# Will this change to a Trainium2 kernel pass its check?

The kernel runs 3 model parts in a row (falcon, hunyuan, whisper) on the 8 cores of one Trainium2 chip. It is written with Tile and Bass and kept as a source tree under src/, which a build step joins into one file. The check builds it, runs it in the instruction-level simulator with the race detector on, and compares the outputs with a reference. The source before the change passes.

## The change

~~~diff
--- a/src/common/exchange.py
+++ b/src/common/exchange.py
@@ -1,4 +1,6 @@
-from src.common.types import GROUPS
+from concourse.replica_groups import get_hbm_peer
+from src.common.types import ENG, GROUPS
+SLOTS = 128
 class Exchange:
     def __init__(self, env):
         self.env, self.tc = env, env.tc
@@ -13,4 +15,16 @@
         self.run([(out, in_, {"repeat": pattern})], stream)
     def all_to_all(self, out, in_, pattern="R p S f -> S p R f", stream=None):
         self.run([(out, in_, {"rearrange": pattern})], stream)
+    def swap_pair(self, moves, stream=None):
+        outs = [out for out, _ in moves]
+        with self.tc.collective(replica_groups=GROUPS, shared_outs=outs, sems=1, stream=stream) as cc:
+            engines = set()
+            for arm in self.tc.SwitchCoreId([ENG.Pool], n=SLOTS):
+                peer = get_hbm_peer(arm.pa)
+                for out, in_ in moves:
+                    cc.remote_dma(out, in_, remote_sem=cc.sems[0], pid=peer.peer_pid, routing_id=peer.peer_routing_id,
+                                  dma_engine_mask=peer.peer_dma_mask)
+                engines.add(peer.peer_dma_mask.bit_count())
+            cc.wait_inc(cc.sems[0], engines.pop() * len(moves), acquire=outs)
+            assert not engines
 
--- a/src/falcon/stages.py
+++ b/src/falcon/stages.py
@@ -18,17 +18,19 @@
         env, plan, ins = self.env, self.plan, self.env.ins
         span = plan.rest.again()
         n1 = Norm1(env, span)
-        xs = [n1.fetch(i) for i in range(2)]
-        env.stream.pump("f_wk1")
-        xs.append(n1.fetch(2))
-        env.stream.pump("f_wv1")
-        xs += [n1.fetch(i) for i in range(3, 5)]
         cols = self.cols = columns(env, "f_vec", [
             ("g_a", ins["falcon_g_a"], 128), ("b_a", ins["falcon_b_a"], 128), ("b_q", ins["falcon_b_q"], 128),
             ("b_k", ins["falcon_b_k"], 128), ("b_up", ins["falcon_b_up"], 128)], plan.small, span, 7)
         cols["b_q8"] = env.tile("f_bq8", [128, 2], F32, plan.small)[:]
         env.nc.vector.tensor_scalar_mul(cols["b_q8"], cols["b_q"], qkv.SCALE)
+        xs = [n1.fetch(0)]
+        env.stream.pump("f_wq0")
+        xs.append(n1.fetch(1))
+        env.stream.pump("f_wk1")
+        xs.append(n1.fetch(2))
         bv = row(env, "f_bv", ins["falcon_b_v"], plan.small)
+        env.stream.pump("f_wv1")
+        xs += [n1.fetch(i) for i in range(3, 5)]
         constant_rows(env, plan, span.sub(10 * 1024 + 128))
         h_at = [span.take(KD * 256 * 2) for _ in range(2)]
         for g, (i0, n) in enumerate(GROUPS):
--- a/src/hunyuan/ffn.py
+++ b/src/hunyuan/ffn.py
@@ -3,8 +3,8 @@
 from src.common.types import ALU, BF, F32
 from src.hunyuan.config import CHUNKS, D, KD, MH
 class Part:
-    def __init__(self, env, name, n, x, gate, y, stream):
-        self.env, self.name, self.n, self.x, self.gate, self.y, self.stream = env, name, n, x, gate, y, stream
+    def __init__(self, env, name, n, x, gate, y):
+        self.env, self.name, self.n, self.x, self.gate, self.y = env, name, n, x, gate, y
     def gather(self, h_t, first, span):
         env = self.env
         self.bytes = span.sub(9 * KD * self.n * 2 + 64)
@@ -12,7 +12,7 @@
         mine = env.tile(self.name + "_mine", [128, KD, self.n], BF, span)
         self.h = env.tile(self.name + "_hall", [128, 8, KD, self.n], BF, span)
         env.nc.gpsimd.tensor_copy(mine[:], h_t[:, :, first:first + self.n])
-        env.exchange.gather(self.h[:].rearrange("p r k t -> p r (k t)"), mine[:].rearrange("p k t -> p (k t)"), stream=self.stream)
+        env.exchange.gather(self.h[:].rearrange("p r k t -> p r (k t)"), mine[:].rearrange("p k t -> p (k t)"))
     def up(self, bias, groups, span, banks):
         env, n = self.env, 8 // groups
         w = env.stream.take("h_wup")
@@ -23,7 +23,7 @@
             hid = self.hid[:, :, n * g * self.n:n * (g + 1) * self.n]
             ffn.up(env, lambda k, m: w[:, k, 128 * m:128 * m + 128], KD, MH, self.h, cores, hid, bias, banks)
             self.pieces.append((hid, lambda send, j, cores=cores: send[:, cores, j, :], lambda ps: ps.rearrange("p (r t) -> p r t", t=self.n)))
-    def down(self, bias, chunks, span, banks, sum_banks):
+    def down(self, bias, chunks, span, banks, sum_banks, stream=None):
         env, n = self.env, self.n
         size, slots = max(c for _, c in chunks) * n * 8 * 2, self.bytes.again() if len(chunks) > 1 else span
         at = [slots.take(size) for _ in range(4 if len(chunks) > 1 else 2)]
@@ -35,7 +35,7 @@
             env.nc.vector.tensor_tensor(t, ps, self.gate[0:n, c], ALU.mult)
             env.nc.vector.tensor_tensor(self.y[:, c], t, self.x[0:n, c], ALU.add)
         for m0, count in chunks:
-            sums.run(self.pieces, m0, count, slice(0, n), close, banks, sum_banks, self.stream)
+            sums.run(self.pieces, m0, count, slice(0, n), close, banks, sum_banks, stream)
 ALL_CHUNKS = ((0, D // 128),)
 assert NEXT + MORE == 96 and CHUNKS
 
--- a/src/hunyuan/stages.py
+++ b/src/hunyuan/stages.py
@@ -105,24 +105,26 @@
         norm_turn(env, self.h_t, self.x1[:], EPS, self.mod[4], self.mod[3], temp, "h_n3", (6, 7))
         self.x_more = env.tile("h_x_more", [MORE, D], F32, span)
         env.nc.gpsimd.dma_start(out=self.x_more[:], in_=self.x1[NEXT:OWN, :])
-    def feed_forward(self, part, first, groups, chunks, span, banks, sum_banks):
-        part.gather(self.h_t, first, span)
-        part.up(self.b_up, groups, span, banks)
-        part.down(self.b_down, chunks, span, banks, sum_banks)
     def feed_next(self, y, span, banks, sum_banks):
         self.y_next = y
-        self.feed_forward(Part(self.env, "h_next", NEXT, self.x1, self.gates[1], y, None), 0, 1, ALL_CHUNKS, span, banks, sum_banks)
+        part = Part(self.env, "h_next", NEXT, self.x1, self.gates[1], y)
+        part.gather(self.h_t, 0, span)
+        part.up(self.b_up, 1, span, banks)
+        part.down(self.b_down, ALL_CHUNKS, span, banks, sum_banks)
     def feed_more(self, span, banks, sum_banks, stream):
         self.y_more = self.env.tile("h_y_more", [MORE, D], BF, span)
-        part = Part(self.env, "h_more", MORE, self.x_more, self.gates[1], self.y_more, stream)
-        self.feed_forward(part, NEXT, 2, CHUNKS, span, banks, sum_banks)
+        part = Part(self.env, "h_more", MORE, self.x_more, self.gates[1], self.y_more)
+        part.gather(self.h_t, NEXT, span)
+        part.up(self.b_up, 2, span, banks)
+        part.down(self.b_down, CHUNKS, span, banks, sum_banks, stream)
         self.env.stream.done("h_wup", *[f"h_wdn{m}" for m in range(0, MH, 2)])
-    def store(self, stream=None):
+    def collect(self, stream):
         env = self.env
-        every = env.nc.dram_tensor("hunyuan_every", [8, OWN, D], BF, addr_space="Shared")
-        env.exchange.run([(every[:, 0:NEXT, :], self.y_next[:], {"repeat": "R p f -> S R p f"}),
-                          (every[:, NEXT:OWN, :], self.y_more[:], {"repeat": "R p f -> S R p f"})], stream)
+        self.every = env.nc.dram_tensor("hunyuan_every", [8, OWN, D], BF, addr_space="Shared")
+        env.exchange.run([(self.every[:, 0:NEXT, :], self.y_next[:], {"repeat": "R p f -> S R p f"}),
+                          (self.every[:, NEXT:OWN, :], self.y_more[:], {"repeat": "R p f -> S R p f"})], stream)
+    def store(self):
         for block in BLOCKS[0:2]:
-            dst, src = rows_in_order(every, *block, D)(env.outs[1])
-            env.nc.sync.dma_start(out=dst, in_=src)
+            dst, src = rows_in_order(self.every, *block, D)(self.env.outs[1])
+            self.env.nc.sync.dma_start(out=dst, in_=src)
 
--- a/src/schedule.py
+++ b/src/schedule.py
@@ -14,8 +14,8 @@
 from src.whisper import plan as whisper_plan
 from src.whisper.config import D as WD, T as WT
 from src.whisper.stages import Whisper
-SBUF = 191 * 1024
-CONST, HAND, KEEP, RING = 2560, 4096, 27 * 1024, 62 * 1024
+SBUF = 212736
+CONST, HAND, KEEP, RING = 2560, 5632, 27 * 1024, 62 * 1024
 def run(tc, ins, outs):
     pools = tc.sbuf_pool(name="sbuf", bufs=1), tc.psum_pool(name="psum", bufs=1)
     with pools[0] as sbuf, pools[1] as psum, tc.manual_schedule(engines={ENG.SP}):
@@ -29,7 +29,7 @@
         work = span.sub(span.left, "work")
         env.stream.plan(falcon_plan.qkv_loads(ins) + falcon_plan.out_loads(ins))
         env.stream.plan(falcon_plan.ffn_loads(ins) + hunyuan_plan.loads(ins))
-        env.stream.plan(whisper_plan.loads_before(ins) + whisper_plan.loads(ins))
+        env.stream.plan(whisper_plan.loads(ins))
         falcon, hunyuan = Falcon(env, work.again()), Hunyuan(env, keep)
         falcon.projections()
         falcon.attention(hunyuan.fetch)
@@ -40,26 +40,23 @@
         falcon.up()
         falcon.down_first(hand_over.again())
         hunyuan.attention_input(falcon.y[0:OWN, 0:D], Span(work.end - 12 * 1024, 12 * 1024), free.again())
-        falcon.down_later((0, 1, 2, 3), (4, 5), "late")
+        falcon.down_later((0, 1, 2, 3), (4, 5), None)
+        tail = Span(work.end - 8 * 1024, 8 * 1024)
         hunyuan.attention(Span(free.end, work.end - 12 * 1024 - free.end))
+        whisper = Whisper(env, Span(work.start, free.end - work.start))
+        whisper.fetch(falcon.plan.att.end - 8 * 1024, tail.start)
+        spot = Span(hunyuan.work.end - 12 * 1024, 12 * 1024)
+        whisper.before(spot, (6, 7))
+        hunyuan.cross_attention()
+        hunyuan.norm3(hunyuan.work.again(), falcon.plan.att.end - 8 * 1024)
         falcon.store()
-        hunyuan.cross_attention()
-        hunyuan.norm3(hunyuan.work.again(), free.again())
-        span = Span(hunyuan.work.start + 11 * 1024, hunyuan.work.end - hunyuan.work.start - 11 * 1024)
-        hunyuan.feed_next(env.tile("h_y_next", [NEXT, D], BF, hand_over.again()), free.again(), (0, 1, 2), (3, 4, 5))
-        hunyuan.feed_more(span.again(), (0, 1, 2), (3, 4), "late")
-        hunyuan.store("late")
-        late = work.again()
-        x = whisper_input(env, hunyuan.y_next, late)
-        whisper = Whisper(env, late.sub(26 * 1024))
-        whisper.before(late.again_from(), (0, 1, 2, 3, 4, 5))
-        whisper.run(x, late)
-def whisper_input(env, y, span):
-    mine = env.nc.dram_tensor("whisper_mine", [NEXT, WD], BF)
-    every = env.nc.dram_tensor("whisper_every", [8, NEXT, WD], BF)
-    env.nc.sync.dma_start(out=mine[:, :], in_=y[:, 0:WD])
-    env.exchange.gather(every[:, :, :], mine[:, :], "R p f -> S R p f")
-    x = env.tile("w_x", [WT, WD], BF, span)
-    env.nc.sync.dma_start(out=x[:], in_=every[:, :, :].rearrange("r t c -> (r t) c"))
-    return x
+        parts = Span(hunyuan.work.start + 11 * 1024, 40 * 1024)
+        hunyuan.feed_next(env.tile("h_y_next", [NEXT, D], BF, hand_over.start), parts.sub(10752), (0, 1, 2), (3, 4, 5))
+        x = env.tile("w_x", [WT, WD], BF, hand_over.start + D * 2)
+        env.exchange.gather(x[:], hunyuan.y_next[:, 0:WD], "R p f -> S (R p) f")
+        hunyuan.feed_more(parts, (6, 7), (6, 7), "late")
+        hunyuan.collect("late")
+        late = Span(parts.end, work.end - parts.end)
+        whisper.run(x, Span(hunyuan.keep.start, 8192 + 5760), late)
+        hunyuan.store()
 
--- a/src/whisper/config.py
+++ b/src/whisper/config.py
@@ -4,6 +4,7 @@
 KD, MH = D // 128, HID // 8 // 128
 MEM = 1536
 R_TILES = MEM // 128
+HALF = MEM // 2
 EPS = 1e-5
 SCALE = 0.125
 N4 = D // 4
--- a/src/whisper/cross_kv.py
+++ b/src/whisper/cross_kv.py
@@ -1,34 +1,35 @@
 from src.common.turn import turn_all
 from src.common.types import BF, F32
 from src.common.vectors import add_row, row
-from src.whisper.config import CHUNKS, D, E, G, HEADS, KD, MEM, R_TILES
-def run(env, b_ck, k_t, v, temp, banks):
+from src.whisper.config import CHUNKS, D, E, G, HALF, HEADS, KD, R_TILES
+def inputs(env, temp):
+    return row(env, "w_bcv", env.ins["whisper_b_cv"], temp)
+def run(env, b_cv, b_ck, k_t, v, temp, banks):
     nc, ins = env.nc, env.ins
-    b_cv = row(env, "w_bcv", ins["whisper_b_cv"], temp)
-    nc.vector.memset(k_t[E:E + 2, :, :], 1.0)
-    nc.vector.memset(v[:], 1.0)
-    mem_at = [temp.take(D * 2) for _ in range(4)]
-    mem_t = env.tile("w_mem_t", [128, KD, MEM], BF, temp)
+    nc.gpsimd.memset(k_t[E:E + 2, :, :], 1.0)
+    nc.gpsimd.memset(v[:], 1.0)
+    mem_at, mem_t_at = [temp.take(D * 2) for _ in range(2)], [temp.take(D * 2) for _ in range(2)]
     w_ck, w_cv = env.stream.take("w_wck"), env.stream.take("w_wcv")
-    for j in range(R_TILES):
-        m = env.tile("w_mem", [128, D], BF, mem_at[j % 4])
+    for j in range(R_TILES // 2):
+        m = env.tile("w_mem", [128, D], BF, mem_at[j % 2])
+        mem_t = env.tile("w_mem_t", [128, KD, 128], BF, mem_t_at[j % 2])
         env.stream.load(m[:], ins["whisper_mem"][128 * j:128 * j + 128, :])
-        cols = slice(128 * j, 128 * j + 128)
-        turn_all(env, mem_t[:, :, cols], m, 128, 128, KD, banks[0:2])
-        ps = env.bank("w_cv_ps", [128, G], F32, banks[2 + j % 2])
+        turn_all(env, mem_t, m, 128, 128, KD, banks[0:1])
+        ps = env.bank("w_cv_ps", [128, G], F32, banks[1])
         add_row(env, ps[:], b_cv[:], 128)
         for k in range(KD):
-            nc.tensor.matmul(ps[:], mem_t[:, k, cols], w_cv[:, k, :], start=False, stop=k == KD - 1)
+            nc.tensor.matmul(ps[:], mem_t[:, k, :], w_cv[:, k, :], start=False, stop=k == KD - 1)
         env.evac.copy(v[:, j, :, 0:E], ps[:].rearrange("p (h e) -> p h e", h=HEADS))
-        if j % 4 < 3:
-            continue
-        cols = slice(128 * (j - 3), 128 * (j + 1))
+        cols = slice(128 * j, 128 * j + 128)
         for c, (at, width) in enumerate(CHUNKS):
-            ps = env.bank("w_ck_ps", [128, 512], F32, banks[4 + c % 2])
+            ps = env.bank("w_ck_ps", [128, 128], F32, banks[c % 2])
             for k in range(KD):
-                nc.tensor.matmul(ps[0:width, :], w_ck[:, k, at:at + width], mem_t[:, k, cols], start=k == 0, stop=k == KD - 1)
+                nc.tensor.matmul(ps[0:width, :], w_ck[:, k, at:at + width], mem_t[:, k, :], start=k == 0, stop=k == KD - 1)
             for i in range(width // E):
                 p = slice(E * i, E * i + E)
                 env.evac.affine(k_t[0:E, at // E + i, cols], ps[p, :], 1.0, b_ck[p, c:c + 1])
-    env.stream.done("w_wck", "w_wcv")
+    half = R_TILES // 2
+    moves = [(k_t[0:E, i, HALF:], k_t[0:E, i, 0:HALF]) for i in range(HEADS)]
+    moves.append((v[:, half:, :, :].rearrange("p j h e -> p (j h e)"), v[:, 0:half, :, :].rearrange("p j h e -> p (j h e)")))
+    env.exchange.swap_pair(moves, "late")
 
--- a/src/whisper/plan.py
+++ b/src/whisper/plan.py
@@ -4,7 +4,7 @@
 SPEC = {
     **{f"whisper_w_{n}": (None, QUAD) for n in ("q", "k", "v", "cq", "ck", "cv")},
     **{f"whisper_b_{n}": (QUAD,) for n in ("q", "k", "v", "cq", "ck", "cv")},
-    "whisper_w_up": (None, ALL), "whisper_b_up": (ALL,), "whisper_w_down": (ALL, None), "whisper_b_down": (ALL,),
+    "whisper_mem": ("hbm", None), "whisper_w_up": (None, ALL), "whisper_b_up": (ALL,), "whisper_w_down": (ALL, None), "whisper_b_down": (ALL,),
 }
 def loads_before(ins):
     return [rows(f"w_w{n}", ins[f"whisper_w_{n}"], 0, KD) for n in ("ck", "cv")]
--- a/src/whisper/stages.py
+++ b/src/whisper/stages.py
@@ -1,13 +1,16 @@
 from src.common.norms import norm_turn
 from src.common.types import BF, F32
 from src.common.vectors import columns, row, rows_of
-from src.whisper import cross, cross_kv, ffn, self_attn, wide
+from src.whisper import cross, cross_kv, ffn, plan, self_attn, wide
 from src.whisper.config import D, E, EPS, G, HEADS, K_AUG, KD, MEM, R_TILES, SCALE, T, V_W
 class Whisper:
     def __init__(self, env, keep):
         self.env, self.keep = env, keep
         self.k_t = env.tile("w_ck_t", [128, HEADS, MEM], BF, keep)
         self.v = env.tile("w_cv", [128, R_TILES, HEADS, V_W], BF, keep)
+    def fetch(self, k_at, v_at):
+        for load, at in zip(plan.loads_before(self.env.ins), (k_at, v_at)):
+            self.env.stream.side(load, at)
     def before(self, temp, banks):
         env, ins = self.env, self.env.ins
         vec = [(n, ins[f"whisper_{n}"], 128) for n in ("g_a", "b_a", "g_c", "b_c", "g_m", "b_m")]
@@ -18,43 +21,42 @@
         one = columns(env, "w_bck1", [("b", cb[256:G], 64)], self.keep, temp, banks[0])["b"]
         env.nc.vector.tensor_copy(b_ck[:, 0:2], two)
         env.nc.vector.tensor_copy(b_ck[:, 2:3], one)
-        cross_kv.run(env, b_ck[:], self.k_t, self.v, temp, banks)
-    def run(self, x, work):
+        cross_kv.run(env, cross_kv.inputs(env, temp), b_ck[:], self.k_t, self.v, temp, banks)
+    def run(self, x, keep, span):
         env, ins, nc, cols = self.env, self.env.ins, self.env.nc, self.cols
-        x1, x2 = (env.tile(n, [T, D], F32, work) for n in ("w_x1", "w_x2"))
-        span = work.sub(work.left)
-        rest = span.again()
-        bias = rows_of(env, "w_bqkv", [ins[f"whisper_b_{n}"] for n in "qkv"], rest)
-        b_o, b_cq, b_co, b_up, b_down = (row(env, f"w_b{n}", ins[f"whisper_b_{n}"], rest) for n in ("o", "cq", "co", "up", "down"))
-        q_t, k_t = (env.tile(n, [128, HEADS, T], BF, rest) for n in ("w_q", "w_k"))
-        v = env.tile("w_v", [T, HEADS, V_W], BF, rest)
-        mix = env.tile("w_mix", [T, HEADS, E], BF, rest)
-        h = env.tile("w_h", [128, KD, T], BF, rest)
-        nc.vector.memset(v[:], 1.0)
-        temp = rest.sub(rest.left)
-        norm_turn(env, h, x, EPS, cols["g_a"], cols["b_a"], temp.again(), "w_n", (6, 7))
+        x1 = env.tile("w_x1", [T, D], F32, keep)
+        b_cq, b_up, b_down = (row(env, f"w_b{n}", ins[f"whisper_b_{n}"], keep) for n in ("cq", "up", "down"))
+        bias = rows_of(env, "w_bqkv", [ins[f"whisper_b_{n}"] for n in "qkv"], span)
+        b_o, b_co = (row(env, f"w_b{n}", ins[f"whisper_b_{n}"], span) for n in ("o", "co"))
+        q_t, k_t = (env.tile(n, [128, HEADS, T], BF, keep) for n in ("w_q", "w_k"))
+        v = env.tile("w_v", [T, HEADS, V_W], BF, keep)
+        mix = env.tile("w_mix", [T, HEADS, E], BF, keep)
+        h = env.tile("w_h", [128, KD, T], BF, keep)
+        nc.gpsimd.memset(v[:], 1.0)
+        temp = span.sub(span.left)
+        norm_turn(env, h, x, EPS, cols["g_a"], cols["b_a"], temp.again(), "w_n", (4, 5))
         ps = self_attn.project(env, h, env.stream.take("w_wqkv"), bias, 3, (0, 1, 2))
         env.stream.done("w_wqkv")
         t = temp.again()
         self_attn.to_rows(env, q_t, ps[0], SCALE, t, 3)
         self_attn.to_rows(env, k_t, ps[1], 1.0, t, 4)
         env.evac.copy(v[:, :, 0:E], ps[2][:].rearrange("p (h e) -> p h e", h=HEADS))
-        self_attn.attend(env, q_t, k_t, v, mix, t, (5, 6, 7))
+        self_attn.attend(env, q_t, k_t, v, mix, t, (5, 3, 4))
         t = temp.again()
         wide.project(env, "o", wide.gather_mix(env, mix, t, 4), b_o, x, x1, (0, 1, 2, 3))
-        norm_turn(env, h, x1[:], EPS, cols["g_c"], cols["b_c"], temp.again(), "w_n", (6, 7))
+        norm_turn(env, h, x1[:], EPS, cols["g_c"], cols["b_c"], temp.again(), "w_n", (4, 5))
         t = temp.again()
         q_t = env.tile("w_cq", [128, HEADS, T], BF, t)
         ps = self_attn.project(env, h, env.stream.take("w_wcq"), b_cq, 1, (0,))
         env.stream.done("w_wcq")
         self_attn.to_rows(env, q_t, ps[0], SCALE, t, 4)
-        cross.attend(env, q_t, self.k_t, self.v, mix, t, 1, 4, (5, 6), 7)
+        cross.attend(env, q_t, self.k_t, self.v, mix, t, 1, 4, (0, 4), 5)
         t = temp.again()
-        wide.project(env, "co", wide.gather_mix(env, mix, t, 4), b_co, x1, x2, (0, 1, 2, 3))
-        norm_turn(env, h, x2[:], EPS, cols["g_m"], cols["b_m"], temp.again(), "w_n", (6, 7))
+        wide.project(env, "co", wide.gather_mix(env, mix, t, 4), b_co, x1, x1, (0, 1, 2, 3))
+        norm_turn(env, h, x1[:], EPS, cols["g_m"], cols["b_m"], temp.again(), "w_n", (4, 5))
         t = temp.again()
         y = env.tile("w_y", [T, D], BF, t)
-        ffn.run(env, h, b_up, b_down, x2, y, t, (0, 1, 2, 3))
+        ffn.run(env, h, b_up, b_down, x1, y, t, (0, 1, 2, 3))
         env.nc.sync.dma_start(out=env.outs[2][:, :], in_=y[:])
         assert K_AUG == E + 2
 
~~~

## Review

The change adds a pairwise exchange with remote_dma, moves the Whisper key and value work before Hunyuan's cross attention, and re-places many tiles by hand. What do the spans work, keep, hand_over and free cover before the change, and in which order do the stages run?

~~~text
$ cat -n src/schedule.py | sed -n '1,64p'
1	from src.common.arena import Arena, Span
2	from src.common.consts import Consts
3	from src.common.env import Env
4	from src.common.evac import Evac
5	from src.common.exchange import Exchange
6	from src.common.owners import NEXT
7	from src.common.stream import Stream
8	from src.common.types import BF, ENG
9	from src.falcon import plan as falcon_plan
10	from src.falcon.stages import Falcon
11	from src.hunyuan import plan as hunyuan_plan
12	from src.hunyuan.config import D, OWN
13	from src.hunyuan.stages import Hunyuan
14	from src.whisper import plan as whisper_plan
15	from src.whisper.config import D as WD, T as WT
16	from src.whisper.stages import Whisper
17	SBUF = 191 * 1024
18	CONST, HAND, KEEP, RING = 2560, 4096, 27 * 1024, 62 * 1024
19	def run(tc, ins, outs):
20	    pools = tc.sbuf_pool(name="sbuf", bufs=1), tc.psum_pool(name="psum", bufs=1)
21	    with pools[0] as sbuf, pools[1] as psum, tc.manual_schedule(engines={ENG.SP}):
22	        env = Env(tc, ins, outs, Arena(sbuf, psum))
23	        span = Span(0, SBUF, "sbuf")
24	        env.consts = Consts(env, span.sub(CONST, "constants"))
25	        env.exchange, env.evac = Exchange(env), Evac(env)
26	        env.stream = Stream(env, span.sub(RING, "ring"))
27	        hand_over = span.sub(HAND, "hand-over")
28	        keep = span.sub(KEEP, "what does not depend on the layer before")
29	        work = span.sub(span.left, "work")
30	        env.stream.plan(falcon_plan.qkv_loads(ins) + falcon_plan.out_loads(ins))
31	        env.stream.plan(falcon_plan.ffn_loads(ins) + hunyuan_plan.loads(ins))
32	        env.stream.plan(whisper_plan.loads_before(ins) + whisper_plan.loads(ins))
33	        falcon, hunyuan = Falcon(env, work.again()), Hunyuan(env, keep)
34	        falcon.projections()
35	        falcon.attention(hunyuan.fetch)
36	        falcon.output()
37	        falcon.send()
38	        free = Span(falcon.plan.att.start, 16896)
39	        hunyuan.before(free.again(), (6, 7))
40	        falcon.up()
41	        falcon.down_first(hand_over.again())
42	        hunyuan.attention_input(falcon.y[0:OWN, 0:D], Span(work.end - 12 * 1024, 12 * 1024), free.again())
43	        falcon.down_later((0, 1, 2, 3), (4, 5), "late")
44	        hunyuan.attention(Span(free.end, work.end - 12 * 1024 - free.end))
45	        falcon.store()
46	        hunyuan.cross_attention()
47	        hunyuan.norm3(hunyuan.work.again(), free.again())
48	        span = Span(hunyuan.work.start + 11 * 1024, hunyuan.work.end - hunyuan.work.start - 11 * 1024)
49	        hunyuan.feed_next(env.tile("h_y_next", [NEXT, D], BF, hand_over.again()), free.again(), (0, 1, 2), (3, 4, 5))
50	        hunyuan.feed_more(span.again(), (0, 1, 2), (3, 4), "late")
51	        hunyuan.store("late")
52	        late = work.again()
53	        x = whisper_input(env, hunyuan.y_next, late)
54	        whisper = Whisper(env, late.sub(26 * 1024))
55	        whisper.before(late.again_from(), (0, 1, 2, 3, 4, 5))
56	        whisper.run(x, late)
57	def whisper_input(env, y, span):
58	    mine = env.nc.dram_tensor("whisper_mine", [NEXT, WD], BF)
59	    every = env.nc.dram_tensor("whisper_every", [8, NEXT, WD], BF)
60	    env.nc.sync.dma_start(out=mine[:, :], in_=y[:, 0:WD])
61	    env.exchange.gather(every[:, :, :], mine[:, :], "R p f -> S R p f")
62	    x = env.tile("w_x", [WT, WD], BF, span)
63	    env.nc.sync.dma_start(out=x[:], in_=every[:, :, :].rearrange("r t c -> (r t) c"))
64	    return x
~~~

While src/schedule.py shows the order of stages, the placement rules lie in src/common. How does the arena place tiles?

~~~text
$ grep -rnE . src/common/arena.py
1:from math import prod
2:from src.common.types import size_of
3:ALIGN = 32
4:BANK = 2048
5:def bytes_of(shape, dtype):
6:    return prod(shape[1:]) * size_of(dtype)
7:class Span:
8:    def __init__(self, start, size, name="span"):
9:        self.start, self.end, self.at, self.name = start, start + size, start, name
10:    def take(self, size):
11:        at = self.at
12:        self.at += -(-size // ALIGN) * ALIGN
13:        assert self.at <= self.end, f"{self.name}: {self.at - self.end} bytes too many"
14:        return at
15:    def sub(self, size, name=None):
16:        return Span(self.take(size), size, name or self.name)
17:    def again(self):
18:        return Span(self.start, self.end - self.start, self.name)
19:    def again_from(self):
20:        return Span(self.at, self.end - self.at, self.name)
21:    @property
22:    def left(self):
23:        return self.end - self.at
24:class Arena:
25:    def __init__(self, sbuf, psum):
26:        self.sbuf, self.psum = sbuf, psum
27:    def tile(self, name, shape, dtype, at):
28:        if isinstance(at, Span):
29:            at = at.take(bytes_of(shape, dtype))
30:        return self.sbuf.tile(list(shape), dtype, name=name, offset=at)
31:    def bank(self, name, shape, dtype, bank):
32:        return self.psum.tile(list(shape), dtype, name=name, offset=bank * BANK)
~~~

The arena's lines showed that each SBUF tile has a fixed offset; the offsets of att were not shown. What are the start and end of att, small and rest?

~~~text
$ cat -n src/falcon/plan.py | sed -n '1,24p'
1	from src.common.stream import rows
2	from src.common.types import ALL, BF
3	from src.falcon.config import HEADS, KD, MH, T, TILES, V_W
4	SPEC = {
5	    "falcon_w_q": (None, ALL), "falcon_w_k": (None, ALL), "falcon_w_v": (None, ALL),
6	    "falcon_b_q": (ALL,), "falcon_b_k": (ALL,), "falcon_b_v": (ALL,), "falcon_slope": (ALL,),
7	    "falcon_w_up": (None, ALL), "falcon_b_up": (ALL,), "falcon_w_down": (ALL, None),
8	}
9	def qkv_loads(ins):
10	    return [rows(f"f_w{w}{part}", ins[f"falcon_w_{w}"], part * 1024, 8) for w in "qkv" for part in range(2)]
11	def out_loads(ins):
12	    return [rows(f"f_wo{p}{r}", ins["falcon_w_o"], 256 * r + 128 * p, 1) for p in range(2) for r in range(8)]
13	def ffn_loads(ins):
14	    up = [rows(f"f_wup{k}", ins["falcon_w_up"], 128 * k, 4) for k in range(0, KD, 4)]
15	    return up + [rows(f"f_wdn{m}", ins["falcon_w_down"], 128 * m, 2) for m in range(0, MH, 2)]
16	class Plan:
17	    def __init__(self, env, work):
18	        self.small = work.sub(10 * 1024, "falcon small")
19	        self.att = work.sub(25088, "falcon att")
20	        self.rest = work.sub(work.left, "falcon rest")
21	        att = self.att.again()
22	        self.q = env.tile("f_q", [128, HEADS, T], BF, att)
23	        self.k = env.tile("f_k", [128, HEADS, T], BF, att)
24	        self.v = env.tile("f_v", [128, TILES, HEADS, V_W], BF, att)
~~~

How does Hunyuan place its tiles, and what spans do hunyuan.work and hunyuan.keep name?

~~~text
$ cat -n src/hunyuan/stages.py | sed -n '1,80p'
1	from src.common.arena import Span
2	from src.common.norms import norm_turn
3	from src.common.owners import BLOCKS, MORE, NEXT, rows_in_order
4	from src.common.turn import turn_all
5	from src.common.types import ALU, BF, F32
6	from src.common.vectors import add_row, columns, row, rows_of
7	from src.hunyuan import cross, cross_kv, modulate, plan, qkv
8	from src.hunyuan.config import CHUNKS, D, E, EPS, HEADS, K_AUG, KD, MEM, MH, MINE, N4, OWN, ROOT, SCALE, T, TILES, V_W
9	from src.hunyuan.ffn import ALL_CHUNKS, Part
10	from src.hunyuan.self_attn import SelfAttention
11	class Hunyuan:
12	    def __init__(self, env, keep):
13	        self.env, self.small = env, keep.sub(1024)
14	        self.keep = keep.sub(keep.left)
15	    def fetch(self, temp):
16	        env, ins = self.env, self.env.ins
17	        w_mod, w_ckv = plan.loads_before(ins)
18	        env.stream.side(w_ckv, temp)
19	        self.text = cross_kv.inputs(env, temp)
20	        self.cond = modulate.inputs(env, temp)
21	        env.stream.side(w_mod, self.keep.start)
22	    def before(self, temp, banks):
23	        env, ins, keep = self.env, self.env.ins, self.keep
24	        span = temp.again()
25	        g = columns(env, "h_gain", [(n, ins[f"hunyuan_g_{n}"], E) for n in ("qn", "kn", "cqn", "ckn")], self.small, span, banks[0])
26	        for n in g:
27	            env.nc.vector.tensor_scalar_mul(g[n], g[n], ROOT * (SCALE if "q" in n else 1.0))
28	        self.gain = {n: v[0:E, :] for n, v in g.items()}
29	        self.b_up = columns(env, "h_bup", [("b", ins["hunyuan_b_up"], 128)], self.small, span, banks[0])["b"]
30	        every = modulate.compute(env, *self.cond, span, banks)
31	        self.k_all = env.tile("h_k_all", [E, 8, MINE, MEM], BF, keep)
32	        self.v_all = env.tile("h_v_all", [128, 8, 2, MINE, V_W], BF, keep)
33	        self.mod, self.gates = modulate.fetch(env, every, keep, span, banks[0])
34	        cross_kv.run(env, *self.text, self.gain["ckn"], self.k_all, self.v_all, temp.again(), banks)
35	    def attention_input(self, x, temp, span):
36	        env, ins = self.env, self.env.ins
37	        self.x = x
38	        self.rows = rows_of(env, "h_bqkv", [ins[f"hunyuan_b_{n}"] for n in "qkv"], temp), row(env, "h_bo", ins["hunyuan_b_o"], temp)
39	        mine = env.tile("h_ht", [128, KD, OWN], BF, temp)
40	        self.h = env.tile("h_hall", [128, KD, T], BF, span)
41	        norm_turn(env, mine, x, EPS, self.mod[1], self.mod[0], temp, "h_n1", (6, 7))
42	        env.exchange.gather(self.h[:].rearrange("p k (r t) -> p k r t", t=OWN), mine[:], "R p k t -> S p k R t")
43	        env.stream.hold(self.h[:])
44	    def attention(self, work):
45	        env, ins, nc, x, h = self.env, self.env.ins, self.env.nc, self.x, self.h
46	        span = work.again()
47	        bias, b_o = self.rows
48	        q, k = (env.tile(n, [128, MINE, T], BF, span) for n in ("h_q", "h_k"))
49	        v = env.tile("h_v", [128, TILES, MINE, V_W], BF, span)
50	        nc.gpsimd.memset(q[64:128, :, :], 0.0)
51	        nc.gpsimd.memset(k[64:96, :, :], 0.0)
52	        nc.gpsimd.memset(k[96:K_AUG, :, :], 1.0)
53	        nc.gpsimd.memset(v[:, :, :, E:V_W], 1.0)
54	        temps = [span.sub(4096) for _ in range(2)]
55	        mix = env.tile("h_mix", [E, 8, MINE, OWN], BF, span)
56	        all_mix = env.tile("h_all_mix", [E, 8, MINE, OWN], BF, span)
57	        att = SelfAttention(env, q, k, v, span)
58	        self.x1 = env.tile("h_x1", [OWN, D], F32, work.end - D * 4)
59	        self.work = Span(work.start, work.end - D * 4 - work.start)
60	        for i in range(TILES):
61	            qkv.project(env, i, h, bias, (self.gain["qn"], self.gain["kn"]), q, k, v, temps[i % 2].again(), (2 * (i % 2), 2 * (i % 2) + 1), (4, 5))
62	        env.stream.done("h_wqkv")
63	        for head in range(MINE):
64	            att.row_max(head, (0, 2), 6)
65	        for head in range(MINE):
66	            att.head(head, (0, 2), (4, 5))
67	            att.turn(head, mix[:, :, head, :], 7)
68	        flat = "p r h t -> p r (h t)"
69	        env.exchange.all_to_all(all_mix[:].rearrange(flat), mix[:].rearrange(flat))
70	        ps = [env.bank("h_y_ps", [OWN, N4], F32, b) for b in range(4)]
71	        for n in range(4):
72	            add_row(env, ps[n][:], b_o[:, N4 * n:N4 * n + N4], OWN)
73	        for r in range(8):
74	            w = env.stream.take(f"h_wo{r}")
75	            for i in range(MINE):
76	                for n in range(4):
77	                    nc.tensor.matmul(ps[n][:], all_mix[:, r, i, :], w[:, i, N4 * n:N4 * n + N4], start=False, stop=r == 7 and i == 1)
78	            env.stream.done(f"h_wo{r}")
79	        for n in range(4):
80	            c = slice(N4 * n, N4 * n + N4)
~~~

Work starts at 2560+63488+5632+27648 = 99328, so att runs from 109568 to 134656, free to 126464, where the change puts w_wck. What does Hunyuan's cross attention and norm3 put into its work span?

~~~text
$ cat -n src/hunyuan/stages.py | sed -n '79,127p'
79	        for n in range(4):
80	            c = slice(N4 * n, N4 * n + N4)
81	            nc.vector.tensor_tensor(self.x1[:, c], ps[n][:], self.gates[0][:, c], ALU.mult)
82	            nc.vector.tensor_tensor(self.x1[:, c], self.x1[:, c], x[:, c], ALU.add)
83	    def cross_attention(self):
84	        env, ins, nc = self.env, self.env.ins, self.env.nc
85	        span = self.work.again()
86	        b_cq, b_co = (row(env, f"h_b{n}", ins[f"hunyuan_b_{n}"], span) for n in ("cq", "co"))
87	        xb = env.tile("h_xb", [OWN, D], BF, span)
88	        x_t, mix_t = (env.tile(n, [128, KD, OWN], BF, span) for n in ("h_xt", "h_mixt"))
89	        q_t = env.tile("h_cq", [128, HEADS, OWN], BF, span)
90	        mix = env.tile("h_cmix", [OWN, HEADS, E], BF, span)
91	        nc.scalar.copy(xb[:], self.x1[:])
92	        turn_all(env, x_t, xb, OWN, 128, KD, (6, 7))
93	        cross.queries(env, x_t, b_cq, self.gain["cqn"], q_t, span.sub(12 * 1024), (0, 1, 2, 3), (6, 7))
94	        cross.attend(env, q_t, self.k_all, self.v_all, mix, span, (0, 2), (6, 7), (4, 5))
95	        turn_all(env, mix_t, mix[:].rearrange("p h e -> p (h e)"), OWN, 128, KD, (6, 7))
96	        names = [f"h_wco{k}" for k in range(KD)]
97	        ps = cross.dense(env, mix_t, lambda k: env.stream.take(names[k])[:, 0, :], b_co, (0, 1, 2, 3), names)
98	        for n in range(4):
99	            c = slice(N4 * n, N4 * n + N4)
100	            nc.vector.tensor_tensor(self.x1[:, c], ps[n][:], self.x1[:, c], ALU.add)
101	    def norm3(self, span, temp):
102	        env = self.env
103	        self.b_down = row(env, "h_bdn", self.env.ins["hunyuan_b_down"], span)
104	        self.h_t = env.tile("h_h3t", [128, KD, OWN], BF, span)
105	        norm_turn(env, self.h_t, self.x1[:], EPS, self.mod[4], self.mod[3], temp, "h_n3", (6, 7))
106	        self.x_more = env.tile("h_x_more", [MORE, D], F32, span)
107	        env.nc.gpsimd.dma_start(out=self.x_more[:], in_=self.x1[NEXT:OWN, :])
108	    def feed_forward(self, part, first, groups, chunks, span, banks, sum_banks):
109	        part.gather(self.h_t, first, span)
110	        part.up(self.b_up, groups, span, banks)
111	        part.down(self.b_down, chunks, span, banks, sum_banks)
112	    def feed_next(self, y, span, banks, sum_banks):
113	        self.y_next = y
114	        self.feed_forward(Part(self.env, "h_next", NEXT, self.x1, self.gates[1], y, None), 0, 1, ALL_CHUNKS, span, banks, sum_banks)
115	    def feed_more(self, span, banks, sum_banks, stream):
116	        self.y_more = self.env.tile("h_y_more", [MORE, D], BF, span)
117	        part = Part(self.env, "h_more", MORE, self.x_more, self.gates[1], self.y_more, stream)
118	        self.feed_forward(part, NEXT, 2, CHUNKS, span, banks, sum_banks)
119	        self.env.stream.done("h_wup", *[f"h_wdn{m}" for m in range(0, MH, 2)])
120	    def store(self, stream=None):
121	        env = self.env
122	        every = env.nc.dram_tensor("hunyuan_every", [8, OWN, D], BF, addr_space="Shared")
123	        env.exchange.run([(every[:, 0:NEXT, :], self.y_next[:], {"repeat": "R p f -> S R p f"}),
124	                          (every[:, NEXT:OWN, :], self.y_more[:], {"repeat": "R p f -> S R p f"})], stream)
125	        for block in BLOCKS[0:2]:
126	            dst, src = rows_in_order(every, *block, D)(env.outs[1])
127	            env.nc.sync.dma_start(out=dst, in_=src)
~~~

What are D, KD, HEADS, MEM, OWN, NEXT, CHUNKS and V_W of Hunyuan and Whisper?

~~~text
$ grep -rnE '^[A-Z][A-Za-z_0-9, ]* = ' src
src/hunyuan/config.py:2:T, D, HID = 768, 1408, 6144
src/hunyuan/config.py:3:OWN, TILES = OWN2, 6
src/hunyuan/config.py:4:HEADS, E = 16, 88
src/hunyuan/config.py:5:MINE = 2
src/hunyuan/config.py:6:KD, MH = D // 128, HID // 8 // 128
src/hunyuan/config.py:7:MEM, MEM_D = 256, 1024
src/hunyuan/config.py:8:KM = MEM_D // 128
src/hunyuan/config.py:9:EPS = 1e-6
src/hunyuan/config.py:10:SCALE = 0.106600358
src/hunyuan/config.py:11:ROOT = float(E) ** 0.5
src/hunyuan/config.py:12:N4 = D // 4
src/hunyuan/config.py:13:CHUNKS = ((0, 3), (3, 3), (6, 3), (9, 2))
src/hunyuan/config.py:14:K_AUG = 98
src/hunyuan/config.py:15:V_W = E + 2
src/hunyuan/modulate.py:4:WIDTH = 6 * D // 8
src/hunyuan/modulate.py:5:PART = WIDTH // 3
src/hunyuan/plan.py:4:SPEC = {
src/hunyuan/self_attn.py:4:HALF = T // 2
src/hunyuan/ffn.py:39:ALL_CHUNKS = ((0, D // 128),)
src/hunyuan/qkv.py:6:QK = 2 * MINE * E
src/whisper/config.py:1:T, D, HID = 96, 1280, 5120
src/whisper/config.py:2:HEADS, E = 5, 64
src/whisper/config.py:3:G = HEADS * E
src/whisper/config.py:4:KD, MH = D // 128, HID // 8 // 128
src/whisper/config.py:5:MEM = 1536
src/whisper/config.py:6:R_TILES = MEM // 128
src/whisper/config.py:7:EPS = 1e-5
src/whisper/config.py:8:SCALE = 0.125
src/whisper/config.py:9:N4 = D // 4
src/whisper/config.py:10:CHUNKS = ((0, 128), (128, 128), (256, 64))
src/whisper/config.py:11:K_AUG = 66
src/whisper/config.py:12:V_W = E + 2
src/whisper/config.py:13:SLICE = D // 8
src/whisper/plan.py:4:SPEC = {
src/schedule.py:17:SBUF = 191 * 1024
src/schedule.py:18:CONST, HAND, KEEP, RING = 2560, 4096, 27 * 1024, 62 * 1024
src/common/owners.py:1:NEXT, MORE, REST = 12, 84, 32
src/common/owners.py:2:OWN2 = NEXT + MORE
src/common/owners.py:3:BLOCKS = ((0, NEXT, 0), (NEXT, MORE, 8 * NEXT), (OWN2, REST, 8 * OWN2))
src/common/arena.py:3:ALIGN = 32
(75 lines in all)
~~~

In norm3 the temp is att.end-8192 = att.start+25088-8192 = att.start+16896, which is free.end and so also hunyuan.work.start, where h_bdn is taken first. What does norm_turn place at temp?

~~~text
$ cat -n src/common/norms.py | sed -n '1,53p'
1	from concourse import mybir
2	from src.common.types import ALU, AX, BF, F32
3	def inv_sqrt(env, out, in_, eps, span, name):
4	    nc, shape = env.nc, list(in_.shape)
5	    v, a = env.tile(name + "_v", shape, F32, span), env.tile(name + "_a", shape, F32, span)
6	    nc.vector.tensor_scalar_add(v[:], in_, eps)
7	    bits = a[:].bitcast(mybir.dt.int32)
8	    nc.vector.tensor_scalar(bits, v[:].bitcast(mybir.dt.int32), 1, None, ALU.logical_shift_right)
9	    nc.vector.tensor_scalar(out.bitcast(mybir.dt.int32), bits, -1.0, float(0x5F3759DF), ALU.mult, ALU.add)
10	    for _ in range(3):
11	        nc.vector.tensor_tensor(a[:], out, out, ALU.mult)
12	        nc.vector.scalar_tensor_tensor(a[:], a[:], -0.5, v[:], ALU.mult, ALU.mult)
13	        nc.vector.scalar_tensor_tensor(out, a[:], 1.5, out, ALU.add, ALU.mult)
14	def row_stats(env, x, eps, span, name):
15	    nc, (p, width) = env.nc, x.shape
16	    parts = next(n for n in range(-(-width // 512), 9) if width % n == 0)
17	    step = width // parts
18	    stats = env.tile(name + "_st", [p, parts, 6], F32, span)
19	    mv = env.tile(name + "_mv", [p, 2], F32, span)
20	    for c in range(parts):
21	        nc.vector.bn_stats(stats[:, c, :], x[:, c * step:(c + 1) * step])
22	    nc.vector.bn_aggr(mv[:], stats[:])
23	    inv = env.tile(name + "_inv", [p, 1], F32, span)
24	    inv_sqrt(env, inv[:], mv[:, 1:2], eps, span, name)
25	    return mv[:, 0:1], inv[:]
26	def normalize(env, out, x, mean, inv):
27	    env.nc.vector.tensor_scalar(out, x, mean, inv, ALU.subtract, ALU.mult)
28	def head_norm(env, out, xs, heads, width, eps, span, name):
29	    nc, p, every = env.nc, xs[0].shape[0], heads * len(xs)
30	    sq = env.tile(name + "_sq", [p, every, width], F32, span)
31	    total, inv = (env.tile(name + n, [p, every], F32, span) for n in ("_sum", "_inv"))
32	    views = [x.rearrange("p (h e) -> p h e", h=heads) for x in xs]
33	    for j, x in enumerate(views):
34	        nc.scalar.square(sq[:, heads * j:heads * j + heads, :], x)
35	    nc.vector.reduce_sum(total[:], sq[:], axis=AX.X)
36	    inv_sqrt(env, inv[:], total[:], width * eps, span, name)
37	    for j, x in enumerate(views):
38	        h = slice(heads * j, heads * j + heads)
39	        nc.vector.tensor_tensor(out[:, h, :], x, inv[:, h].unsqueeze(2).broadcast_to([p, heads, width]), ALU.mult)
40	def norm_turn(env, out, x, eps, scale, shift, span, name, banks):
41	    nc, (n, d) = env.nc, x.shape
42	    mean, inv = row_stats(env, x, eps, span, name)
43	    xn = env.tile(name + "_xn", [n, d], BF, span)
44	    normalize(env, xn[:], x, mean, inv)
45	    per = 1024 // n
46	    for i, k0 in enumerate(range(0, d // 128, per)):
47	        count = min(per, d // 128 - k0)
48	        ps = env.bank("turn_ps", [128, count, n], BF, banks[i % len(banks)])
49	        for k in range(count):
50	            nc.tensor.transpose(ps[:, k, :], xn[:, 128 * (k0 + k):128 * (k0 + k) + 128], env.consts.ident[0:n, 0:n])
51	        for k in range(count):
52	            c = slice(k0 + k, k0 + k + 1)
53	            env.evac.affine(out[:, k0 + k, :], ps[:, k, :], scale[:, c], shift[:, c])
~~~

norm_turn gives its span to six tiles (st, mv, inv, v, a, xn), and Arena.tile takes an integer unchanged, so the integer from norm3 puts all six at 126464, over h_bdn. What do the pages in docs say of overlapping tiles with offset and release?

~~~text
$ grep -rnE 'overlap|offset=|deadlock|stale|released tile|use.after|evict' docs/trainium-docs/programming-models/02-tile.md
(library or docs, not printed)
~~~

The docs page says that a tile's first write waits for the last use of tiles written earlier on its bytes. mv's first write, bn_aggr, itself reads st on the same bytes. What does 02-tile.md, lines 44 to 72, say of such a cycle?

~~~text
$ cat -n docs/trainium-docs/programming-models/02-tile.md | sed -n '44,90p'
(library or docs, not printed)
~~~

By the page, the compile ends in a deadlock if a single instruction reads a tile and writes a different tile placed over it. How does row in src/common/vectors.py load and shape b_down?

~~~text
$ cat -n src/common/vectors.py | sed -n '1,38p'
1	from src.common.types import BF, F32
2	def columns(env, name, entries, span, temp, bank):
3	    nc = env.nc
4	    counts = [v.shape[0] // w for _, v, w in entries]
5	    total = sum(counts)
6	    assert total <= 128
7	    raw = env.tile(name + "_raw", [total, 128], BF, temp)
8	    out = env.tile(name + "_col", [128, total], F32, span)
9	    if any(w < 128 for _, _, w in entries):
10	        nc.vector.memset(raw[:], 0.0)
11	    at, views = 0, {}
12	    for (key, v, w), n in zip(entries, counts):
13	        env.stream.load(raw[at:at + n, 0:w], v[:].rearrange("(k p) -> k p", p=w))
14	        views[key] = out[:, at:at + n]
15	        at += n
16	    turned = env.bank(name + "_ps", [128, total], BF, bank)
17	    nc.tensor.transpose(turned[:], raw[:], env.consts.ident[0:total, 0:total])
18	    nc.vector.tensor_copy(out[:], turned[:])
19	    return views
20	def row(env, name, v, span):
21	    n = v.shape[0]
22	    t = env.tile(name, [1, n], BF, span)
23	    env.stream.load(t[:], v[:].unsqueeze(0))
24	    return t
25	def rows_of(env, name, vs, span):
26	    t = env.tile(name, [1, sum(v.shape[0] for v in vs)], BF, span)
27	    at = 0
28	    for v in vs:
29	        env.stream.load(t[:, at:at + v.shape[0]], v[:].unsqueeze(0))
30	        at += v.shape[0]
31	    return t
32	def spread(env, name, v, p, span):
33	    n = v.shape[0]
34	    t = env.tile(name, [p, n], BF, span)
35	    env.stream.load(t[:], v[:].unsqueeze(0).broadcast_to([p, n]))
36	    return t
37	def add_row(env, ps, bias, rows, start=True, stop=False):
38	    env.nc.tensor.matmul(ps, env.consts.ones[0:1, 0:rows], bias, start=start, stop=stop)
~~~

row gives one tile. Before the likely deadlock, sizes could fail first: what does Hunyuan's Part take from parts, whose two shares are 10752 and 40960-10752 = 30208 bytes?

~~~text
$ cat -n src/hunyuan/ffn.py | sed -n '1,40p'
1	from src.common import ffn
2	from src.common.owners import MORE, NEXT
3	from src.common.types import ALU, BF, F32
4	from src.hunyuan.config import CHUNKS, D, KD, MH
5	class Part:
6	    def __init__(self, env, name, n, x, gate, y, stream):
7	        self.env, self.name, self.n, self.x, self.gate, self.y, self.stream = env, name, n, x, gate, y, stream
8	    def gather(self, h_t, first, span):
9	        env = self.env
10	        self.bytes = span.sub(9 * KD * self.n * 2 + 64)
11	        span = self.bytes.again()
12	        mine = env.tile(self.name + "_mine", [128, KD, self.n], BF, span)
13	        self.h = env.tile(self.name + "_hall", [128, 8, KD, self.n], BF, span)
14	        env.nc.gpsimd.tensor_copy(mine[:], h_t[:, :, first:first + self.n])
15	        env.exchange.gather(self.h[:].rearrange("p r k t -> p r (k t)"), mine[:].rearrange("p k t -> p (k t)"), stream=self.stream)
16	    def up(self, bias, groups, span, banks):
17	        env, n = self.env, 8 // groups
18	        w = env.stream.take("h_wup")
19	        self.hid = env.tile(self.name + "_hid", [128, MH, 8 * self.n], BF, span)
20	        self.pieces = []
21	        for g in range(groups):
22	            cores = slice(n * g, n * g + n)
23	            hid = self.hid[:, :, n * g * self.n:n * (g + 1) * self.n]
24	            ffn.up(env, lambda k, m: w[:, k, 128 * m:128 * m + 128], KD, MH, self.h, cores, hid, bias, banks)
25	            self.pieces.append((hid, lambda send, j, cores=cores: send[:, cores, j, :], lambda ps: ps.rearrange("p (r t) -> p r t", t=self.n)))
26	    def down(self, bias, chunks, span, banks, sum_banks):
27	        env, n = self.env, self.n
28	        size, slots = max(c for _, c in chunks) * n * 8 * 2, self.bytes.again() if len(chunks) > 1 else span
29	        at = [slots.take(size) for _ in range(4 if len(chunks) > 1 else 2)]
30	        half = len(at) // 2
31	        sums = ffn.Sums(env, lambda m, c: env.stream.take(f"h_wdn{m // 2 * 2}")[:, m % 2, c], MH, bias, at[:half], at[half:])
32	        temp = env.tile(self.name + "_yt", [n, 512], F32, span)
33	        def close(ps, c):
34	            t = temp[:, 0:c.stop - c.start]
35	            env.nc.vector.tensor_tensor(t, ps, self.gate[0:n, c], ALU.mult)
36	            env.nc.vector.tensor_tensor(self.y[:, c], t, self.x[0:n, c], ALU.add)
37	        for m0, count in chunks:
38	            sums.run(self.pieces, m0, count, slice(0, n), close, banks, sum_banks, self.stream)
39	ALL_CHUNKS = ((0, D // 128),)
40	assert NEXT + MORE == 96 and CHUNKS
~~~

Part fits: the second share needs 2816+16704+8064+2048 = 29632 of 30208 bytes. No line answered how remote_dma increments. Does the build stop on norm3's integer offset?

## Verdict

1. The change passes norm3 the integer falcon.plan.att.end - 8*1024 as temp, where a Span (free.again()) stood. Arena.tile (src/common/arena.py 27-30) advances only a Span; an integer is used as the offset each time.
2. norm_turn (src/common/norms.py 40-43) and row_stats hand that value to h_n3_st, _mv, _inv, _v, _a and _xn. The Span gave each its own bytes; now all start at one offset.
3. bn_aggr (line 22) reads st and writes mv on the same bytes; tensor_scalar_add (line 6) reads mv and writes v. A first write waits for the last use of the tile written earlier on its bytes. For mv that last use of st is bn_aggr itself; v would wait for mv, which tensor_scalar_add and, later, normalize (line 27) read. The Tile page (02-tile.md, line 62) says that this stops the compile as a deadlock.
4. The offset is att.start+25088-8192 = att.start+16896 = free.end = hunyuan.work.start, where norm3 first takes h_bdn. Its last use lies in feed_next and feed_more, behind the norm: a second cycle.
5. Spans: parts fits (29632 of 30208 bytes), spot holds 768+640+10240 = 11648 of 12288.
6. Open: the increments of swap_pair's remote_dma against wait_inc, and the map of ranks to hbm peers. They weigh less, since the build likely stops first.

Forecast: deadlock.

## The check

~~~text
tile_stack_falcon_hunyuan_whisper.py: 43 modules, 1528 lines
E   concourse.bass_interp.DeadlockException: Deadlock detected!
E   Tile h_n3_st_6054 (needed by I-6056, InstBNStats from src/common/norms.py:21) is waiting for a slot of tag 'offset=126464 bytes=96 bufs=1 align_bytes=32' of pool 'sbuf' (bufs=1); live tiles on the bytes of that tag's free slots: h_bdn_6051.
E   Tile w_wo10_6864 (needed by I-6865, InstDMACopy from src/common/stream.py:48) is waiting for a slot of tag 'offset=29440 bytes=2560 bufs=1 align_bytes=32' of pool 'sbuf' (bufs=1); live tiles on the bytes of that tag's free slots: h_wup_5767.
E   If tiles on the same bytes must be live at the same time, give one of them other bytes, for example with offset= or a larger ring window.
Core 0 deadlocked waiting for tile slot h_n3_st_6054 (space=SB, bytes=12288, tag=Some("offset=126464 bytes=96 bufs=1 align_bytes=32_sbuf_95")) in I-6056
Core 0 deadlocked waiting for tile slot h_n3_st_6054 (space=SB, bytes=12288, tag=Some("offset=126464 bytes=96 bufs=1 align_bytes=32_sbuf_95")) in I-6057
Core 0 deadlocked waiting for tile slot h_n3_st_6054 (space=SB, bytes=12288, tag=Some("offset=126464 bytes=96 bufs=1 align_bytes=32_sbuf_95")) in I-6058
Core 0 deadlocked waiting for tile slot h_n3_st_6054 (space=SB, bytes=12288, tag=Some("offset=126464 bytes=96 bufs=1 align_bytes=32_sbuf_95")) in I-6059
Core 0 deadlocked waiting for tile slot w_wo10_6864 (space=SB, bytes=327680, tag=Some("offset=29440 bytes=2560 bufs=1 align_bytes=32_sbuf_95")) in I-6865
(cores stuck: [0]; every core's waits and its program are in check.log)
1 failed
~~~

## Finding the cause

The build stopped as forecast: h_n3_st waits for bytes at 126464 that h_bdn holds. A disjoint Span, spot, runs from hunyuan.work.end-12288 to hunyuan.work.end, while norm3's lasting tiles need 2816+2112+5632 = 10560 bytes from work.start. Does norm3 pass there?

The message names h_n3_st_6054 for I-6056 (BNStats, src/common/norms.py line 21), which waits for offset 126464, held by h_bdn_6051. norm3 takes h_bdn first from hunyuan.work.again(), whose start is free.end = att.start+16896. The change passes att.end-8*1024 = att.start+25088-8192 as temp, the same address, in place of free.again(). h_bdn is read in feed_next and feed_more, behind the normalization that waits for its bytes: a cycle. The value is also an integer, so st, mv, inv, v, a and xn of norm_turn would all lie on one offset, a second cycle at bn_aggr. The line at fault is the norm3 call in src/schedule.py. The second tile named, w_wo10 waiting for h_wup, is likely a consequence, since h_wup is freed after feed_more.

~~~diff
--- a/src/schedule.py
+++ b/src/schedule.py
@@ -48,7 +48,7 @@
         spot = Span(hunyuan.work.end - 12 * 1024, 12 * 1024)
         whisper.before(spot, (6, 7))
         hunyuan.cross_attention()
-        hunyuan.norm3(hunyuan.work.again(), falcon.plan.att.end - 8 * 1024)
+        hunyuan.norm3(hunyuan.work.again(), spot.again())
         falcon.store()
         parts = Span(hunyuan.work.start + 11 * 1024, 40 * 1024)
         hunyuan.feed_next(env.tile("h_y_next", [NEXT, D], BF, hand_over.start), parts.sub(10752), (0, 1, 2), (3, 4, 5))
~~~

The build should get past norm3, since the temporary tiles of the normalization have their own bytes above h_bdn, h_h3t and h_x_more and below h_x1. The kernel likely builds, runs and passes; the increments of swap_pair's remote_dma are not verified.

~~~text
tile_stack_falcon_hunyuan_whisper.py: 43 modules, 1528 lines
Relative error of output 0 in the simulator: 4.651e-03
Relative error of output 1 in the simulator: 5.015e-03
Relative error of output 2 in the simulator: 6.527e-03
1 passed
~~~

## Why

In src/schedule.py the change passes norm3 the integer falcon.plan.att.end - 8 * 1024 as temp. That address, 126464, is also the start of hunyuan.work, where norm3 first places h_bdn. The later feed_next and feed_more read h_bdn, and the build stopped in Tile's scheduler with h_n3_st waiting and h_bdn live on its bytes. Arena.tile does not advance an integer, so all six temporary tiles of the normalization also shared that offset. The patch to spot.again() removed both overlaps at once and the check passed; the runs do not isolate the second.

The build failed with the normalization's temporary tiles on the bytes of the still needed h_bdn, and the check passed with them in a Span apart from it.

Read before the verdict: src/schedule.py:1-64, src/falcon/plan.py:1-24, src/hunyuan/stages.py:1-80, src/hunyuan/stages.py:79-127, src/common/norms.py:1-53, docs/trainium-docs/programming-models/02-tile.md:44-90, src/common/vectors.py:1-38, src/hunyuan/ffn.py:1-40.
